# Will this change to a Trainium2 kernel pass its check?

The kernel runs 3 model parts in a row (jina, sd15, granite350) on the 8 cores of one Trainium2 chip. It is written with Tile and Bass and kept as a source tree under src/, which a build step joins into one file. The check builds it, runs it in the instruction-level simulator with the race detector on, and compares the outputs with a reference. The source before the change passes.

## The change

~~~diff
--- a/src/jina/qkv.py
+++ b/src/jina/qkv.py
@@ -4,10 +4,7 @@
 ACT, ALU = mybir.ActivationFunctionType, mybir.AluOpType
 def project(k):
     t, ps, c = k.jina, k.ps, k.const
-    used = (
-        *t.x, t.x_t, t.wk, t.wq, t.wc, t.k_ab, t.kq_c, *t.q, c.eye, c.ones, c.raw[0], c.vec[0], c.slope_row,
-        ps.P0, ps.P1, ps.b4, ps.b5, ps.b7,
-    )
+    used = (*t.x, t.x_t, t.wk, t.wq, t.k_ab, *t.q[:2], c.eye, c.ones, c.raw[0], c.vec[0], c.slope_row, ps.P0, ps.b4, ps.b5, ps.b7)
     with Section(k, "j_qkv", *used) as s:
         left = _turn(k, s, 0, None)
         for i in range(6):
@@ -18,27 +15,29 @@
                 k.pe.wait_ge(s.ACT, turned[0])
                 k.pe.wait_ge(s.DVE, turned[1])
             at = slice(128 * i, 128 * i + 128)
-            for bank, w in ((ps.P0, t.wk), (ps.P1, t.wc)):
-                last = mm.acc(k, bank[:, at], ((w[:, f, :], t.x_t[:, f, at]) for f in range(6)))
-            n = s.pe(last)
-            if i == 1:
+            n = s.pe(mm.acc(k, ps.P0[:, at], ((t.wk[:, f, :], t.x_t[:, f, at]) for f in range(6))))
+            if i == 3:
                 _columns(k, s)
-            if i == 3:
                 _leave(k, s, n, 0, 512)
         mine = bass.ds(k.pe_parity * 384, 384)
         q = s.pe(mm.acc(k, ps.b4[:, 0:384], ((t.wq[:, f, :], t.x_t[:, f, mine]) for f in range(6))))
-        a = _leave(k, s, n, 512, 768)
-        bias = lambda i, rows: vectors.column(k, "jina_b_q", i)[rows]
+        _leave(k, s, n, 512, 768)
         k.dve.wait_ge(s.PE, q)
         for h, rows in enumerate((slice(0, 64), slice(64, 128))):
-            s.dve(k.dve.tensor_scalar(out=t.q[h][rows, :], in0=ps.b4[rows, 0:384], scalar1=bias(0, rows), scalar2=0.125, op0=ALU.add, op1=ALU.mult))
-        k.act.wait_ge(s.ACT, a)
-        s.act(k.act.activation(out=t.q[2][0:64, :], in_=ps.P1[64:128, 0:768], func=ACT.Identity, bias=c.vec[0][0:64, 6:7], scale=0.125))
-def values(k):
-    t, ps = k.jina, k.ps
-    banks = (ps.b6, ps.b7, ps.b5)
-    with Section(k, "j_values", t.x_t, t.wv, t.v, *banks) as s:
-        for i, bank in enumerate(banks):
+            bias = vectors.column(k, "jina_b_q", 0)[rows]
+            s.dve(k.dve.tensor_scalar(out=t.q[h][rows, :], in0=ps.b4[rows, 0:384], scalar1=bias, scalar2=0.125, op0=ALU.add, op1=ALU.mult))
+def third(k):
+    t, ps, vec = k.jina, k.ps, k.const.vec[0]
+    with Section(k, "j_third", t.x_t, t.wc, t.wv, t.kq_c, t.q[2], t.v, vec, ps.b4, ps.b5, ps.b6, ps.b7) as s:
+        for bank, a, b in ((ps.b6, 0, 512), (ps.b7, 512, 768)):
+            n = s.pe(mm.acc(k, bank[:, 0 : b - a], ((t.wc[:, f, :], t.x_t[:, f, a:b]) for f in range(6))))
+            k.act.wait_ge(s.PE, n)
+            s.act(k.act.activation(out=t.kq_c[:, a:b], in_=bank[:, 0 : b - a], func=ACT.Identity, bias=vectors.column(k, "jina_b_k", 1)))
+            q = dict(in_=bank[64:128, 0 : b - a], func=ACT.Identity, bias=vec[0:64, 6:7], scale=0.125)
+            left = s.act(k.act.activation(out=t.q[2][0:64, a:b], **q))
+        for i, bank in enumerate((ps.b4, ps.b5, ps.b6)):
+            if i == 2:
+                k.pe.wait_ge(s.ACT, left)
             for j in range(2):
                 block = slice(128 * (2 * i + j), 128 * (2 * i + j) + 128)
                 last = mm.acc(k, bank[:, 192 * j : 192 * j + 192], ((t.x_t[:, f, block], t.wv[:, f, :]) for f in range(6)))
@@ -54,7 +53,7 @@
     s.dve(k.dve.tensor_scalar(out=c.vec[0][:, 6:8], in0=bank[:, 1:3], scalar1=0.125, scalar2=None, op0=ALU.mult))
     d = s.dve(k.dve.tensor_scalar(out=slope[:], in0=bank[:, 8:11], scalar1=-1.0, scalar2=None, op0=ALU.mult))
     s.out(s.DVE, d, slope)
-    k.pe.wait_ge(s.DVE, d)
+    k.dve.wait_ge(s.DVE, d)
 def _turn(k, s, i, left):
     t, ps = k.jina, k.ps
     if left:
@@ -74,9 +73,7 @@
             d = s.dve(k.dve.tensor_copy(out=t.x_t[:, 4:6, at], in_=src))
     return a, d
 def _leave(k, s, n, lo, hi):
-    t, ps = k.jina, k.ps
+    t = k.jina
     k.dve.wait_ge(s.PE, n)
-    s.dve(k.dve.tensor_scalar(out=t.k_ab[:, lo:hi], in0=ps.P0[:, lo:hi], scalar1=vectors.column(k, "jina_b_k", 0), scalar2=None, op0=ALU.add))
-    k.act.wait_ge(s.PE, n)
-    return s.act(k.act.activation(out=t.kq_c[:, lo:hi], in_=ps.P1[:, lo:hi], func=ACT.Identity, bias=vectors.column(k, "jina_b_k", 1)))
+    s.dve(k.dve.tensor_scalar(out=t.k_ab[:, lo:hi], in0=k.ps.P0[:, lo:hi], scalar1=vectors.column(k, "jina_b_k", 0), scalar2=None, op0=ALU.add))
 
--- a/src/schedule.py
+++ b/src/schedule.py
@@ -61,7 +61,6 @@
     s_load.cross(k, None)
     j_qkv.project(k)
     j_attend.biases(k)
-    vectors.make(k, 1, ps.b7)
 def _keys(k):
     next(k.keys)
 def _drip(k, n):
@@ -80,7 +79,7 @@
         if n >= 2:
             j_attend.leave(k, u[n - 2])
         if n == 0:
-            j_qkv.values(k)
+            j_qkv.third(k)
         if n == 7:
             g_load.past_keys(k, 0, token.drop(k))
         if 1 <= n < 10:
@@ -95,6 +94,7 @@
     crit, rest = t.crit, t.rest
     k.keys = g_keys.drip(k)
     _attention(k)
+    vectors.make(k, 1, ps.b6)
     j_mixer.own_rows(k)
     j_mixer.project(k, crit)
     _norm(k, j_mixer.job(k, crit, "a"), lambda: warm(k, ps.P1, 3, 512))
@@ -184,12 +184,11 @@
     norm.rms(k, g_project.job(k, "m"))
     exchange.gather(k, every, t.h[:].rearrange(FLAT))
     norm.finish(k, j_mixer.job(k, rest, "m"))
+    rows_out.turn(k, rest.y_t, rest.y, 6, 64, ps.P0)
+    rows_out.send(k, "j_rest", rest.y, 64, 768, k.outs[0][256:768, :])
     ffn.table(k, ffn.TANH)
-    warm(k, ps.b7, 3)
     ffn.whole(k, g_feed.net(k), (ps.P1, ps.b6, ps.b7), ((ps.b6[:], 0), (ps.b7[:], 0)))
     exchange.scatter(k, sums, every)
-    rows_out.turn(k, rest.y_t, rest.y, 6, 64, ps.P0)
-    rows_out.send(k, "j_rest", rest.y, 64, 768, k.outs[0][256:768, :])
     g_feed.total(k)
     rows_out.turn(k, t.y_t, t.y, 8, 16, ps.P1)
     rows_out.send(k, "g", t.y, 16, 1024, k.outs[2][:, :], parity=False, stream=None)
~~~

## Review

The diff rewrites project, replaces values by third, and turns the wait after the slope tile's write from k.pe to k.dve. In lines 1 to 80 of src/jina/qkv.py before the change, which accesses did the old waits order, and what does the function with the slope tile read and write?

~~~text
$ cat -n src/jina/qkv.py | sed -n '1,80p'
1	from concourse import bass, mybir
2	from src.common import mm, vectors
3	from src.common.section import Section
4	ACT, ALU = mybir.ActivationFunctionType, mybir.AluOpType
5	def project(k):
6	    t, ps, c = k.jina, k.ps, k.const
7	    used = (
8	        *t.x, t.x_t, t.wk, t.wq, t.wc, t.k_ab, t.kq_c, *t.q, c.eye, c.ones, c.raw[0], c.vec[0], c.slope_row,
9	        ps.P0, ps.P1, ps.b4, ps.b5, ps.b7,
10	    )
11	    with Section(k, "j_qkv", *used) as s:
12	        left = _turn(k, s, 0, None)
13	        for i in range(6):
14	            turned = left
15	            if i < 5:
16	                left = _turn(k, s, i + 1, turned)
17	            else:
18	                k.pe.wait_ge(s.ACT, turned[0])
19	                k.pe.wait_ge(s.DVE, turned[1])
20	            at = slice(128 * i, 128 * i + 128)
21	            for bank, w in ((ps.P0, t.wk), (ps.P1, t.wc)):
22	                last = mm.acc(k, bank[:, at], ((w[:, f, :], t.x_t[:, f, at]) for f in range(6)))
23	            n = s.pe(last)
24	            if i == 1:
25	                _columns(k, s)
26	            if i == 3:
27	                _leave(k, s, n, 0, 512)
28	        mine = bass.ds(k.pe_parity * 384, 384)
29	        q = s.pe(mm.acc(k, ps.b4[:, 0:384], ((t.wq[:, f, :], t.x_t[:, f, mine]) for f in range(6))))
30	        a = _leave(k, s, n, 512, 768)
31	        bias = lambda i, rows: vectors.column(k, "jina_b_q", i)[rows]
32	        k.dve.wait_ge(s.PE, q)
33	        for h, rows in enumerate((slice(0, 64), slice(64, 128))):
34	            s.dve(k.dve.tensor_scalar(out=t.q[h][rows, :], in0=ps.b4[rows, 0:384], scalar1=bias(0, rows), scalar2=0.125, op0=ALU.add, op1=ALU.mult))
35	        k.act.wait_ge(s.ACT, a)
36	        s.act(k.act.activation(out=t.q[2][0:64, :], in_=ps.P1[64:128, 0:768], func=ACT.Identity, bias=c.vec[0][0:64, 6:7], scale=0.125))
37	def values(k):
38	    t, ps = k.jina, k.ps
39	    banks = (ps.b6, ps.b7, ps.b5)
40	    with Section(k, "j_values", t.x_t, t.wv, t.v, *banks) as s:
41	        for i, bank in enumerate(banks):
42	            for j in range(2):
43	                block = slice(128 * (2 * i + j), 128 * (2 * i + j) + 128)
44	                last = mm.acc(k, bank[:, 192 * j : 192 * j + 192], ((t.x_t[:, f, block], t.wv[:, f, :]) for f in range(6)))
45	            n = s.pe(last)
46	            k.act.wait_ge(s.PE, n)
47	            s.act(k.act.copy(out=t.v[:, 384 * i : 384 * i + 384], in_=bank[:, 0:384]))
48	def _columns(k, s):
49	    c, bank, slope = k.const, k.ps.b7, k.jina.slope
50	    mm.turn(k, bank[:, 0:8], c.raw[0][:], c.eye[:, 0:8])
51	    n = s.pe(k.pe.matmul(bank[:, 8:11], lhsT=c.ones[0:1, :], rhs=c.slope_row[:], start=True, stop=True))
52	    k.dve.wait_ge(s.PE, n)
53	    s.dve(k.dve.tensor_copy(out=c.vec[0][:, 0:6], in_=bank[:, 0:6]))
54	    s.dve(k.dve.tensor_scalar(out=c.vec[0][:, 6:8], in0=bank[:, 1:3], scalar1=0.125, scalar2=None, op0=ALU.mult))
55	    d = s.dve(k.dve.tensor_scalar(out=slope[:], in0=bank[:, 8:11], scalar1=-1.0, scalar2=None, op0=ALU.mult))
56	    s.out(s.DVE, d, slope)
57	    k.pe.wait_ge(s.DVE, d)
58	def _turn(k, s, i, left):
59	    t, ps = k.jina, k.ps
60	    if left:
61	        k.pe.wait_ge(s.ACT, left[0])
62	        k.pe.wait_ge(s.DVE, left[1])
63	    at = slice(128 * i, 128 * i + 128)
64	    for bank, first, count in ((ps.b4, 0, 4), (ps.b5, 4, 2)):
65	        for f in range(count):
66	            last = mm.turn(k, bank[:, 128 * f : 128 * f + 128], t.x[i][:, 128 * (first + f) : 128 * (first + f) + 128], k.const.eye[:])
67	        n = s.pe(last)
68	        src = bank[:, 0 : 128 * count].rearrange("p (f r) -> p f r", f=count)
69	        if first == 0:
70	            k.act.wait_ge(s.PE, n)
71	            a = s.act(k.act.copy(out=t.x_t[:, 0:4, at], in_=src))
72	        else:
73	            k.dve.wait_ge(s.PE, n)
74	            d = s.dve(k.dve.tensor_copy(out=t.x_t[:, 4:6, at], in_=src))
75	    return a, d
76	def _leave(k, s, n, lo, hi):
77	    t, ps = k.jina, k.ps
78	    k.dve.wait_ge(s.PE, n)
79	    s.dve(k.dve.tensor_scalar(out=t.k_ab[:, lo:hi], in0=ps.P0[:, lo:hi], scalar1=vectors.column(k, "jina_b_k", 0), scalar2=None, op0=ALU.add))
80	    k.act.wait_ge(s.PE, n)
~~~

Those lines showed that line 57 made PE wait for the DVE writes of vec[0] and slope, so the ACT bias reads behind n were ordered through PE; the slope is published by s.out. In the diff's second file, src/schedule.py, around its first three hunks: where do third and vectors.make lie among their neighbours?

~~~text
$ cat -n src/schedule.py | sed -n '28,107p'
28	    k.jina = j_plan.place(k.arena)
29	    k.sd15 = s_plan.place(k.arena, k.jina)
30	    k.granite = g_plan.place(k.arena, k.jina)
31	    k.vec_rows = vectors.table(jina.HEAD_VECTORS, jina.VECTORS, sd15.VECTORS + granite.VECTORS)
32	    with tc.manual_schedule():
33	        _begin(k)
34	        _jina(k)
35	        _sd15(k)
36	        _granite(k)
37	def _norm(k, job, gap):
38	    norm.center(k, job)
39	    gap()
40	    norm.finish(k, job)
41	def _begin(k):
42	    name = lambda layer: [n for n, _ in layer]
43	    t, ps = k.jina, k.ps
44	    consts.make(k)
45	    j_attend.gaps(k)
46	    j_load.keys(k)
47	    j_load.positions(k)
48	    vectors.load(k, name(jina.HEAD_VECTORS), "sp")
49	    j_load.others(k)
50	    ffn.table(k, ffn.LOGS)
51	    k.pe_parity, k.pool_parity = (e.snap(e.partition_id() & 1) for e in (k.pe, k.pool))
52	    for view in (t.q[0][64:128], t.q[1][0:64], t.q[2][64:128], t.v[:, 1152:1216], t.wo_c[64:128], k.sd15.wcq[:, :, 640:688], t.crit.mix[:], t.rest.mix[:]):
53	        k.pool.memset(view, 0.0)
54	    vectors.load(k, name(jina.VECTORS), "sp")
55	    k.pid = k.sp.partition_id()
56	    j_load.own(k)
57	    s_load.memory(k)
58	    s_load.own(k, None)
59	    vectors.load(k, name(sd15.VECTORS + granite.VECTORS), "sp")
60	    g_keys.shift_table(k)
61	    s_load.cross(k, None)
62	    j_qkv.project(k)
63	    j_attend.biases(k)
64	    vectors.make(k, 1, ps.b7)
65	def _keys(k):
66	    next(k.keys)
67	def _drip(k, n):
68	    for _ in range(n):
69	        next(k.drip, None)
70	def _attention(k):
71	    crit, rest = k.jina.crit, k.jina.rest
72	    u = j_attend.units(crit, 0) + j_attend.units(rest, 3)
73	    pair = (k.ps.P0, k.ps.P1)
74	    j_attend.scores(k, u[0], pair[0])
75	    for n in range(11):
76	        if n < 8:
77	            j_attend.scores(k, u[n + 1], pair[(n + 1) % 2])
78	        if n < 9:
79	            j_attend.weigh(k, u[n], pair[n % 2])
80	        if n >= 2:
81	            j_attend.leave(k, u[n - 2])
82	        if n == 0:
83	            j_qkv.values(k)
84	        if n == 7:
85	            g_load.past_keys(k, 0, token.drop(k))
86	        if 1 <= n < 10:
87	            j_attend.invert(k, u[n - 1])
88	            j_attend.turn(k, u[n - 1])
89	        if n >= 2:
90	            j_attend.mix(k, u[n - 2])
91	        if n == 4:
92	            exchange.scatter(k, crit.mix_in[:], crit.mix[:])
93	def _jina(k):
94	    t, ps = k.jina, k.ps
95	    crit, rest = t.crit, t.rest
96	    k.keys = g_keys.drip(k)
97	    _attention(k)
98	    j_mixer.own_rows(k)
99	    j_mixer.project(k, crit)
100	    _norm(k, j_mixer.job(k, crit, "a"), lambda: warm(k, ps.P1, 3, 512))
101	    exchange.gather(k, crit.all[:], crit.x1_b[:].rearrange(FLAT))
102	    exchange.scatter(k, rest.mix_in[:], rest.mix[:], "side")
103	    ffn.table(k, ffn.TANH)
104	    j_mixer.add_bias(k, crit)
105	    _keys(k), _keys(k), warm(k, ps.P0, 3)
106	    there = token.new(k)
107	    banks = (ps.b7[:], 0), (ps.P1[:, 0:512], 0), (ps.P1[:, 512:1024], 1)
~~~

Those lines showed scores of u[0] and u[1] and weigh of u[0] ahead of values, and vectors.make(k, 1, ps.b7) at line 64. Open hazards: vec[0] or slope read unordered by ACT or DVE; kq_c, q[2], v read before third; vec[1] read before its new place; b4 to b7 shared with attention; the moved rest rows. For units, scores and biases in j_attend: which heads and banks come first, and who reads slope?

~~~text
$ cat -n src/jina/attend.py | sed -n '1,80p'
1	from types import SimpleNamespace
2	from concourse import bass, mybir
3	from src.common import mm, vectors
4	from src.common.section import Section
5	ACT, ALU = mybir.ActivationFunctionType, mybir.AluOpType
6	def gaps(k):
7	    gap = k.jina.gap
8	    with Section(k, "j_gaps", gap) as s:
9	        n = s.pool(k.pool.iota(gap[:], [[1, 3], [2, 640]], base=-513, channel_multiplier=-2, allow_small_or_imprecise_dtypes=True))
10	        k.dve.wait_ge(s.POOL, n)
11	        s.dve(k.dve.scalar_tensor_tensor(out=gap[:], in0=gap[:], scalar=-1.0, in1=gap[:], op0=ALU.mult, op1=ALU.max))
12	def biases(k):
13	    t = k.jina
14	    gap = t.gap[:, bass.ds(1 - k.pool_parity, 2), :]
15	    with Section(k, "j_bias", t.gap, t.slope) as s:
16	        for c in range(3):
17	            n = s.pool(k.pool.tensor_scalar(out=t.bias[c][:], in0=gap, scalar1=t.slope[:, c : c + 1], scalar2=None, op0=ALU.mult))
18	            s.out(s.POOL, n, t.bias[c])
19	def window(slot):
20	    return slice(256 - 128 * slot, 640 - 128 * slot)
21	def units(p, first):
22	    return [
23	        SimpleNamespace(p=p, i=i, slot=slot, c=c, b=(first + 3 * i + c) % 3, d=(first + 3 * i + c) % 2)
24	        for i, slot in enumerate(p.part.slots) for c in range(3)
25	    ]
26	def scores(k, u, bank):
27	    t = k.jina
28	    q, key = t.q[u.c], t.kq_c if u.c == 2 else t.k_ab
29	    cols = bass.ds(k.pe_parity * 384 + 128 * u.slot, 128) if u.c == 2 else slice(128 * u.slot, 128 * u.slot + 128)
30	    with Section(k, "j_scores", q, key, bank) as s:
31	        for lo, hi in ((0, 512), (512, 768)):
32	            last = k.pe.matmul(bank[:, lo:hi], lhsT=q[:, cols], rhs=key[:, lo:hi], start=True, stop=True)
33	        s.pe(last)
34	def weigh(k, u, bank):
35	    t, b = k.jina, u.b
36	    both = lambda ap: ap.rearrange("p (a j) -> p a j", a=2)
37	    with Section(k, "j_weigh", t.bias[u.c], t.s[b], t.low[b]) as s:
38	        d = s.dve(k.dve.tensor_tensor_reduce(
39	            out=both(t.s[b][:]), in0=both(bank[:, 0:768]), in1=t.bias[u.c][:, :, window(u.slot)],
40	            scale=-1.0, scalar=3.0e38, op0=ALU.add, op1=ALU.min, accum_out=t.low[b][:],
41	        ))
42	        s.out(s.DVE, d, bank)
43	        k.act.wait_ge(s.DVE, d)
44	        a = s.act(k.act.activation(out=t.p[b][:], in_=t.s[b][:], func=ACT.Exp, bias=t.low[b][:], scale=-1.0, accum_out=t.sum[b][:]))
45	        s.out(s.ACT, a, t.p[b], t.sum[b])
46	def invert(k, u):
47	    t, b, diag = k.jina, u.b, k.jina.diag[u.d]
48	    with Section(k, "j_invert", t.sum[b], t.inv[b], diag, k.const.eye) as s:
49	        d = s.dve(k.dve.reciprocal(out=t.inv[b][:], in_=t.sum[b][:]))
50	        k.dve.wait_ge(s.DVE, d)
51	        s.dve(k.dve.tensor_scalar(out=diag[:], in0=k.const.eye[:], scalar1=t.inv[b][:], scalar2=None, op0=ALU.mult))
52	def turn(k, u):
53	    t, b, b4, b5, pt, diag = k.jina, u.b, k.ps.b4, k.ps.b5, k.jina.pt[u.d][0], k.jina.diag[u.d]
54	    with Section(k, "j_turn", pt, b4) as s:
55	        at = lambda j: slice(128 * j, 128 * j + 128)
56	        for j in range(4):
57	            last = mm.turn(k, b4[:, at(j)], t.p[b][:, at(j)], diag[:])
58	        n = s.pe(last)
59	        k.act.wait_ge(s.PE, n)
60	        s.act(k.act.copy(out=pt[:], in_=b4[:]))
61	        for j in range(2):
62	            last = mm.turn(k, b5[:, at(j)], t.p[b][:, at(4 + j)], diag[:])
63	        s.out(s.PE, s.pe(last), t.p[b], diag, b5)
64	def leave(k, u):
65	    pt, b5 = k.jina.pt[u.d][1], k.ps.b5
66	    with Section(k, "j_leave", pt, b5) as s:
67	        s.dve(k.dve.tensor_copy(out=pt[:], in_=b5[:, 0:256]))
68	def mix(k, u):
69	    t, p, pt, half = k.jina, u.p, k.jina.pt[u.d], u.p.part.half
70	    bank, at, first = ((k.ps.b7, 0, 0), (k.ps.b7, 128, 0), (k.ps.b6, 0, 128))[u.c]
71	    with Section(k, "j_mix", t.v, bank, *([k.const.vec[0], p.mix] if u.c else [])) as s:
72	        v = lambda j: t.v[:, 192 * j + first : 192 * j + first + 128]
73	        turned = [pt[j // 4][:, 128 * (j % 4) : 128 * (j % 4) + 128] for j in range(6)]
74	        n = s.pe(mm.acc(k, bank[:, at : at + 128], ((v(j), turned[j]) for j in range(6))))
75	        s.out(s.PE, n, *pt)
76	        if u.c == 0:
77	            return
78	        blocks = 128 // half
79	        dst = p.mix[:, blocks * u.i : blocks * (u.i + 1), :]
80	        k.act.wait_ge(s.PE, n)
~~~

The order of lines 62 to 64 and 74 to 90 of src/schedule.py is known. Which lines of src/common/section.py define the methods of the class named in src/jina/qkv.py line 3?

~~~text
$ grep -rnE 'def |class |wait_ge|then_inc|clear' src/common/section.py
1:class Section:
2:    def __init__(self, k, name, *used):
6:    def __enter__(self):
9:    def __exit__(self, kind, *rest):
14:    def out(self, sem, count, *tensors):
16:    def _count(self, sem, inst):
17:        inst.then_inc(sem, 1)
20:    def pe(self, inst):
22:    def act(self, inst):
24:    def dve(self, inst):
26:    def pool(self, inst):
~~~

In src/jina/attend.py units order the heads c 0, 1, 2, so kq_c and q[2] are first read by scores of u[2] at n 1, after third, and v by mix at n 2; biases reads slope on POOL. The grep gave no wait in Section itself. How do lines 1 to 40 of src/common/section.py order a block and its tiles?

~~~text
$ cat -n src/common/section.py | sed -n '1,40p'
1	class Section:
2	    def __init__(self, k, name, *used):
3	        self.used, self.ended, self.done, self.total = used, [], {}, {}
4	        self.PE, self.ACT, self.DVE, self.POOL = k.sems
5	        self._body = k.tc.tile_critical(name=name, done=self.done)
6	    def __enter__(self):
7	        self._body.__enter__()
8	        return self
9	    def __exit__(self, kind, *rest):
10	        if kind is None:
11	            for sem, n in self.total.items():
12	                self.done.setdefault((sem, n), []).extend(t[:] for t in self.used)
13	        return self._body.__exit__(kind, *rest)
14	    def out(self, sem, count, *tensors):
15	        self.done.setdefault((sem, count), []).extend(t[:] for t in tensors)
16	    def _count(self, sem, inst):
17	        inst.then_inc(sem, 1)
18	        self.total[sem] = self.total.get(sem, 0) + 1
19	        return self.total[sem]
20	    def pe(self, inst):
21	        return self._count(self.PE, inst)
22	    def act(self, inst):
23	        return self._count(self.ACT, inst)
24	    def dve(self, inst):
25	        return self._count(self.DVE, inst)
26	    def pool(self, inst):
27	        return self._count(self.POOL, inst)
~~~

The places of third, vectors.make and the rest rows are known from src/schedule.py and the diff, but not who else touches their tiles. Over the whole of src/, which lines name vectors, vec, raw, slope or rest.y?

~~~text
$ grep -rnE 'vectors\.(make|column|load)|\.vec\[|\.raw\[|vec_rows|slope|rest\.y|y_t\b|\.vec\b' src
src/schedule.py:31:    k.vec_rows = vectors.table(jina.HEAD_VECTORS, jina.VECTORS, sd15.VECTORS + granite.VECTORS)
src/schedule.py:48:    vectors.load(k, name(jina.HEAD_VECTORS), "sp")
src/schedule.py:54:    vectors.load(k, name(jina.VECTORS), "sp")
src/schedule.py:59:    vectors.load(k, name(sd15.VECTORS + granite.VECTORS), "sp")
src/schedule.py:64:    vectors.make(k, 1, ps.b7)
src/schedule.py:113:    vectors.make(k, 2, ps.b4)
src/schedule.py:123:    _norm(k, s_own.first_job(k, crit.y_t), turn)
src/schedule.py:129:    s_own.residual(k, crit.y_t)
src/schedule.py:151:    rows_out.turn(k, crit.y_t, crit.y, 6, 32, ps.P0)
src/schedule.py:171:    g_project.start(k, k.sd15.y_t)
src/schedule.py:181:    rows_out.turn(k, k.sd15.y_t, k.sd15.y, 5, 32, ps.P0)
src/schedule.py:191:    rows_out.turn(k, rest.y_t, rest.y, 6, 64, ps.P0)
src/schedule.py:192:    rows_out.send(k, "j_rest", rest.y, 64, 768, k.outs[0][256:768, :])
src/schedule.py:194:    rows_out.turn(k, t.y_t, t.y, 8, 16, ps.P1)
src/common/norm.py:18:        s.dve(k.dve.tensor_tensor(out=t.w[:], in0=t.c[:], in1=vectors.columns(k, j.gain, j.tiles, j.n), op=ALU.mult))
src/common/norm.py:36:            d = s.dve(k.dve.tensor_tensor(out=out, in0=t.c[:], in1=vectors.columns(k, j.bias, j.tiles, j.n), op=ALU.add))
src/common/norm.py:45:        d = s.dve(k.dve.tensor_tensor(out=t.w[:], in0=j.z, in1=vectors.columns(k, j.gain, j.tiles, j.n), op=ALU.mult))
src/common/rows_out.py:4:def turn(k, y_t, y, tiles, rows, bank):
src/common/rows_out.py:5:    with Section(k, "rows", y_t, y, bank, k.const.eye) as s:
src/common/rows_out.py:7:            last = mm.turn(k, bank[0:rows, 128 * m : 128 * m + 128], y_t[:, m, :], k.const.eye[:])
src/common/consts.py:11:    c.slope_row = r.place("slope_row", [1, 3])
src/common/consts.py:14:    c.vec = [r.place(f"vec{i}", [128, n], F32) for i, n in enumerate((8, 128, 128))]
src/common/vectors.py:16:        tile, at, widths = k.vec_rows[name]
src/common/vectors.py:17:        raw, src, done = k.const.raw[tile], k.ins[name], 0
src/common/vectors.py:29:    with Section(k, "vectors", c.raw[tile], c.eye, c.vec[tile], bank) as s:
src/common/vectors.py:30:        cols = c.vec[tile].shape[1]
src/common/vectors.py:31:        n = s.pe(mm.turn(k, bank[:, 0:cols], c.raw[tile][:], c.eye[:, 0:cols]))
src/common/vectors.py:33:        s.act(k.act.copy(out=c.vec[tile][:], in_=bank[:, 0:cols]))
src/common/vectors.py:35:    return k.const.vec[k.vec_rows[name][0]]
src/common/vectors.py:37:    tile, at, _ = k.vec_rows[name]
src/common/vectors.py:38:    return k.const.vec[tile][0:rows, at + i : at + i + 1]
src/common/vectors.py:40:    tile, at, _ = k.vec_rows[name]
src/common/vectors.py:41:    return k.const.vec[tile][:, at : at + count].unsqueeze(2).to_broadcast([128, count, n])
src/common/ffn.py:19:    bias = vectors.column(k, f"{net.name}_b_gate", m, w)
src/common/ffn.py:35:    d = s.dve(k.dve.scalar_tensor_tensor(out=q, in0=up[0:w], scalar=vectors.column(k, f"{net.name}_b_up", m, w), in1=g, op0=ALU.add, op1=ALU.mult))
src/jina/config.py:7:    "jina_slope": (HEADS4,),
src/jina/plan.py:25:    t.slope = r.place("j_slope", [128, 3], F32)
src/jina/plan.py:43:    p.y_t = r.place(f"j_y_t_{n}", [128, TILES, rows])
src/jina/mixer.py:11:    with Section(k, "j_own", t.xo, t.xo_t, bank, eye, k.const.vec[1]) as s:
src/jina/mixer.py:22:                out=t.xo_t[:, tiles], in0=bank[:, 0:288].rearrange("p (m r) -> p m r", m=3), in1=vectors.columns(k, "jina_b_o", TILES, 96)[:, tiles], op=ALU.add
(72 lines in all)
~~~

Section publishes every listed tile at the final counts of its block, and s.out at a given count; vec[1] is listed by the block at src/jina/mixer.py line 11. The grep also pointed to placements in src/jina/plan.py. Third keeps wc, x_t and vec[0] alive past scores and weigh: which tiles in src/jina/plan.py share their bytes, above all wc, kq_c, q, s, p and bias?

~~~text
$ cat -n src/jina/plan.py | sed -n '1,75p'
1	from types import SimpleNamespace
2	from src.common.arena import F32
3	from src.jina.config import CRIT, D, HIDDEN, REST, TILES
4	def place(arena):
5	    t = SimpleNamespace(crit=SimpleNamespace(part=CRIT), rest=SimpleNamespace(part=REST))
6	    _attention(t, arena.region("jina_attn"))
7	    w = arena.region("jina_weights")
8	    t.wo_ab, t.wo_c = (w.place(f"j_wo_{x}", [128, 4, D]) for x in ("ab", "c"))
9	    t.w_gate, t.w_up = (w.place(f"j_w_{x}", [128, TILES, HIDDEN]) for x in ("gate", "up"))
10	    t.w_down = w.place("j_w_down", [128, HIDDEN // 128, D])
11	    r = arena.region("jina_rows")
12	    for p in (t.crit, t.rest):
13	        _rows(p, r)
14	        _feed(p, r)
15	    t.gap = arena.region("jina_rows", t.crit.scratch).place("j_gap", [128, 3, 640], F32)
16	    t.xo = r.place("j_xo", [96, D])
17	    t.xo_t = r.place("j_xo_t", [128, TILES, 96], F32)
18	    t.y_s = r.place("s_y", [32, 640])
19	    return t
20	def _attention(t, r):
21	    t.x = [r.place(f"j_x{i}", [128, D]) for i in range(6)]
22	    t.x_t = r.place("j_x_t", [128, TILES, D])
23	    t.wk, t.wq, t.wc = (r.place(f"j_w{x}", [128, TILES, 128]) for x in "kqc")
24	    t.wv = r.place("j_wv", [128, TILES, 192])
25	    t.slope = r.place("j_slope", [128, 3], F32)
26	    t.bias = [r.place(f"j_bias{c}", [128, 2, 640], F32) for c in range(3)]
27	    t.k_ab, t.kq_c = r.place("j_k_ab", [128, D]), r.place("j_kq_c", [128, D])
28	    t.q = [r.place("j_q_a", [128, 384]), r.place("j_q_b", [128, 384]), r.place("j_q_c", [128, D])]
29	    t.v = r.place("j_v", [128, 6 * 192 + 64])
30	    t.s = [r.place(f"j_s{i}", [128, D], F32) for i in range(3)]
31	    t.p = [r.place(f"j_p{i}", [128, D]) for i in range(3)]
32	    t.pt = [(r.place(f"j_pt{i}", [128, 512]), r.place(f"j_pt_b{i}", [128, 256])) for i in range(2)]
33	    t.diag = [r.place(f"j_diag{i}", [128, 128]) for i in range(2)]
34	    t.low, t.sum, t.inv = ([r.place(f"j_{x}{i}", [128, 1], F32) for i in range(3)] for x in ("low", "sum", "inv"))
35	def _rows(p, r):
36	    n, rows = p.part.name, p.part.rows
37	    p.mix = r.place(f"j_mix_{n}", [128, 8, rows])
38	    p.mix_in = r.place(f"j_mix_in_{n}", [128, 8, rows])
39	    p.x1 = r.place(f"j_x1_{n}", [128, TILES, rows], F32)
40	    p.x1_b = r.place(f"j_x1_b_{n}", [128, TILES, rows])
41	    p.all = r.place(f"j_all_{n}", [128, 8, TILES * rows])
42	    p.sums = r.place(f"j_sums_{n}", [128, 8, TILES * rows])
43	    p.y_t = r.place(f"j_y_t_{n}", [128, TILES, rows])
44	    p.y = r.place(f"j_y_{n}", [rows, D])
45	    p.z, p.c, p.w = (r.place(f"j_{x}_{n}", [128, TILES, rows], F32) for x in "zcw")
46	    p.z_b, p.q = (r.place(f"j_{x}_{n}", [128, TILES, rows]) for x in ("z_b", "q"))
47	    p.r = r.place(f"j_r_{n}", [128, 2, rows], F32)
48	def _feed(p, r):
49	    n, rows = p.part.name, p.part.count
50	    p.scratch = r.used
51	    p.big = [[r.place(f"j_f{i}{j}_{n}", [128, rows], F32) for i in range(3)] for j in range(2 if rows == 256 else 1)]
52	    p.hid = [r.place(f"j_hid{m}_{n}", [128, rows]) for m in range(3)]
~~~

Placement of c.slope_row and c.vec was pointed out at src/common/consts.py lines 11 and 14, and vectors.make now comes after attention. Does any line of src/common/consts.py place raw[1] and vec[1] on bytes that others take over?

~~~text
$ cat -n src/common/consts.py | sed -n '1,50p'
1	from types import SimpleNamespace
2	import numpy as np
3	from concourse import mybir
4	from src.common.arena import F32
5	from src.common.section import Section
6	ALU = mybir.AluOpType
7	def place(arena):
8	    r = arena.consts
9	    c = SimpleNamespace()
10	    c.eye, c.ones = r.place("eye", [128, 128]), r.place("ones", [128, 128])
11	    c.slope_row = r.place("slope_row", [1, 3])
12	    c.eps = {e: r.place(f"eps{e}", [128, 1], F32) for e in (1e-05, 1e-06)}
13	    c.raw = [r.place(f"vec_raw{i}", [128, 128]) for i in range(3)]
14	    c.vec = [r.place(f"vec{i}", [128, n], F32) for i, n in enumerate((8, 128, 128))]
15	    return c
16	def make(k):
17	    c, ramp = k.const, k.granite.shift
18	    with Section(k, "consts", *c.eps.values()) as s:
19	        d = s.dve(k.dve.memset(c.ones[:], 1.0))
20	        s.out(s.DVE, d, c.ones)
21	        n = s.pool(k.pool.iota(ramp[:], [[1, 128]], base=0, channel_multiplier=-1, allow_small_or_imprecise_dtypes=True))
22	        for t in c.raw:
23	            d = s.dve(k.dve.memset(t[:], 0.0))
24	            s.out(s.DVE, d, t)
25	        k.dve.wait_ge(s.POOL, n)
26	        d = s.dve(k.dve.tensor_scalar(out=c.eye[:], in0=ramp[:], scalar1=0.0, scalar2=None, op0=ALU.is_equal))
27	        s.out(s.DVE, d, c.eye, ramp)
28	        for e, t in c.eps.items():
29	            s.dve(k.dve.memset(t[:], e))
~~~

Those lines showed wc, x_t, wv, kq_c, s, p and bias placed one after another in one region, and raw[1] and vec[1] in the consts region; the banks were not shown. Section passes a name and done to tile_critical, so entry waits are decided in the library. Where is tile_critical defined?

~~~text
$ grep -rnE tile_critical lib/concourse
(library or docs, not printed)
~~~

The moved rest rows are still open. The diff's last hunk moves rows_out.turn and send of rest ahead of ffn.whole and drops a warm on b7. Which lines of src/schedule.py stand around that place, and which blocks use P0, rest.y_t and rest.y before and after?

~~~text
$ cat -n src/schedule.py | sed -n '145,200p'
145	    s_cross.scores(k)
146	    drip(1)()
147	    s_cross.values(k)
148	    s_cross.project(k)
149	    _norm(k, s_cross.job(k, "m"), turn)
150	    exchange.gather(k, every, t.h[:].rearrange(FLAT))
151	    rows_out.turn(k, crit.y_t, crit.y, 6, 32, ps.P0)
152	    rows_out.send(k, "j_crit", crit.y, 32, 768, k.outs[0][0:256, :])
153	    ffn.table(k, ffn.TANH)
154	    s_cross.add_bias(k, "sd15_b_down")
155	    j_mixer.add_bias(k, rest)
156	    drip(2)()
157	    there = token.new(k)
158	    ffn.whole(k, s_feed.net(k), (ps.P1, ps.b6, ps.b7), ((ps.b7[:], 0), (ps.P1[:, 0:512], 0), (ps.P1[:, 512:1024], 1)), there)
159	    g_load.past_values(k, 0, 3, there)
160	    exchange.scatter(k, sums, every)
161	    ffn.table(k, ffn.LOGS)
162	    g_keys.rotation(k)
163	    drip(6)()
164	    exchange.scatter(k, rest.sums[:], rest.all[:], "side")
165	    s_feed.total(k)
166	    g_load.past_values(k, 3, 4, token.drop(k))
167	    g_load.weights(k, ("gate", "up", "down"), None)
168	def _granite(k):
169	    t, ps, rest, crit = k.granite, k.ps, k.jina.rest, k.jina.crit
170	    every, sums = t.all[:, :, 0:128], t.sums[:, :, 0:128]
171	    g_project.start(k, k.sd15.y_t)
172	    norm.rms(k, g_project.job(k, "a"))
173	    _keys(k)
174	    g_project.project(k)
175	    _keys(k)
176	    g_attend.scores(k)
177	    j_mixer.total(k, rest)
178	    g_attend.weights(k)
179	    norm.center(k, j_mixer.job(k, rest, "m"))
180	    g_attend.values(k)
181	    rows_out.turn(k, k.sd15.y_t, k.sd15.y, 5, 32, ps.P0)
182	    rows_out.send(k, "s", k.sd15.y, 32, 640, k.outs[1][:, :])
183	    g_feed.out_project(k)
184	    norm.rms(k, g_project.job(k, "m"))
185	    exchange.gather(k, every, t.h[:].rearrange(FLAT))
186	    norm.finish(k, j_mixer.job(k, rest, "m"))
187	    ffn.table(k, ffn.TANH)
188	    warm(k, ps.b7, 3)
189	    ffn.whole(k, g_feed.net(k), (ps.P1, ps.b6, ps.b7), ((ps.b6[:], 0), (ps.b7[:], 0)))
190	    exchange.scatter(k, sums, every)
191	    rows_out.turn(k, rest.y_t, rest.y, 6, 64, ps.P0)
192	    rows_out.send(k, "j_rest", rest.y, 64, 768, k.outs[0][256:768, :])
193	    g_feed.total(k)
194	    rows_out.turn(k, t.y_t, t.y, 8, 16, ps.P1)
195	    rows_out.send(k, "g", t.y, 16, 1024, k.outs[2][:, :], parity=False, stream=None)
~~~

Lines 150 to 158 show the crit rows turned between a gather and ffn.whole; the moved rest rows stand after norm.finish at line 186, with P1, b6 and b7 passed to ffn.whole. The grep pointed to the definition at lib/concourse/tile_rust.pyi line 849. What do its lines say of done?

~~~text
$ cat -n lib/concourse/tile_rust.pyi | sed -n '849,925p'
(library or docs, not printed)
~~~

Those lines gave the signature with done mapping a semaphore and count to access patterns, and did not show the entry waits or how counts restart. vec[0], written on DVE in project and read on ACT in third, depends on that. Which lines of docs say what done promises a later reader?

~~~text
$ grep -rnE 'done=|`done`|tile_critical|[Cc]ritical (body|section)' docs
(library or docs, not printed)
~~~

The grep pointed to docs/trainium-docs/programming-models/02-tile.md lines 118 to 160: the instructions of one body get no waits on one another from Tile, counts start at its entry, and tiles listed under several keys are finished only when all are reached. The exact entry wait per engine was not read. Does the changed kernel pass the check?

## Verdict

1. The change moves wc, kq_c and q[2] from project to third, _columns from i 1 to i 3, vectors.make(k, 1) behind attention onto b6, and the rest rows ahead of ffn.whole.
2. Weightiest risk: qkv.py line 57 held PE until vec[0] was written, so ACT and DVE, waiting for later PE counts, read it ordered. Now DVE waits for its own count d directly before _leave's bias read, and project has no ACT reader of vec[0] left. Third lists vec[0]; project lists it at its final counts (section.py 11-12), so Tile likely orders third's ACT reads. slope keeps s.out at d for biases on POOL.
3. Inside third, ACT waits n for b6 and b7; PE waits left before it rewrites b6. b4 and b5 are fresh, and their v copies wait n.
4. attend.py 21-33 and 68-74, and schedule.py 74-90: kq_c and q[2] are first read by u[2] at n 1, v by mix at n 2, both after third.
5. plan.py 21-34 places wc apart from s, p and bias in its region; the plans of sd15 and granite were not read.
6. consts.py 13-14 keeps raw[1] and vec[1] in consts; the reader seen, own_rows (mixer.py 11), follows make. The usage list was cut at 40 of 72 lines, so this stays partly open.
7. The rest rows follow norm.finish; ffn.whole is handed P1, b6 and b7. The send's queue was not read and is open, though crit rows stand likewise at lines 150-158.

Forecast: passes.

## The check

~~~text
tile_stack_jina_sd15_granite350.py: 36 modules, 1520 lines
Relative error of output 0 in the simulator: 3.979e-03
Relative error of output 1 in the simulator: 7.113e-03
Relative error of output 2 in the simulator: 7.384e-03
1 passed
~~~

## What the pass rests on

The run answered yes: one test passed, with output errors from 3.979e-03 to 7.384e-03. Line 57's replacement wait now stands between DVE's writes of vec[0] in _columns and DVE's bias reads in _leave, and Tile does not make the instructions of one body wait for one another. With that wait taken away, does the race detector report the read of vec[0]?

The wait k.dve.wait_ge(s.DVE, d) at the end of _columns orders the DVE writes of c.vec[0], through the in-order counts up to d, ahead of the first _leave, whose tensor_scalar reads a vec[0] column as scalar1 on DVE. The waits left there, on PE counts, say nothing about those writes, because the n of the first _leave is counted before the matmuls of _columns, whose results the writes copy. Issue order on one engine alone is likely not taken as completion, so without the wait the read of vec[0] should be a data race inside j_qkv.

~~~diff
--- a/src/jina/qkv.py
+++ b/src/jina/qkv.py
@@ -53,7 +53,6 @@
     s.dve(k.dve.tensor_scalar(out=c.vec[0][:, 6:8], in0=bank[:, 1:3], scalar1=0.125, scalar2=None, op0=ALU.mult))
     d = s.dve(k.dve.tensor_scalar(out=slope[:], in0=bank[:, 8:11], scalar1=-1.0, scalar2=None, op0=ALU.mult))
     s.out(s.DVE, d, slope)
-    k.dve.wait_ge(s.DVE, d)
 def _turn(k, s, i, left):
     t, ps = k.jina, k.ps
     if left:
~~~

The build likely passes, and the run likely stops with a RaceCondition on DVE between the write of vec0 in _columns and the bias read of the first _leave in j_qkv.

~~~text
tile_stack_jina_sd15_granite350.py: 36 modules, 1519 lines
E   concourse.bass_interp.WorkerRaceCondition: Worker process crashed during simulation: 1 (exit code 1), 2 (exit code 1), 3 (exit code 1), 4 (exit code 1), 5 (exit code 1), 6 (exit code 1), 7 (exit code 1), 8 (exit code 1)
E   Worker 1 raised bass_rust.RaceCondition: Single-core race (core 0)
E   READ(timed_kernel/vec0_102) without proper synchronization with prior op WRITE(timed_kernel/vec0_102) which is DVE instruction #14, but this READ is only synchronized with DVE instructions through #12.
E   Prior Instruction I-537 : DVE TensorCopy wait:S[pe_count]>=15 out=[dt.float32@timed_kernel/vec0_102_set:[[8, 128], [1, 6]]] in=[dt.float32@b7_set:[[512, 128], [1, 6]]]  update:S[dve_count]++1 layer=timed_kernel
E   Current Instruction I-541 : DVE TensorScalarPtr wait:S[pe_count]>=14 out=[dt.bfloat16@timed_kernel/j_k_ab_120_set:[[768, 128], [1, 512]]] in=[dt.float32@P0_set:[[1024, 128], [1, 512]], dt.float32@timed_kernel/vec0_102_set+2:[[8, 128], [1, 1]]] op0=AluOpType.add reverse0=False op1=AluOpType.bypass reverse1=False apply_transpose=False is_tensor_scalar_addr=False is_scalar_tensor_tensor=False is_tensor_tensor_scan=False negate_second_output=False  update:S[dve_count]++1 layer=timed_kernel
E   Prior WRITE AP: PhysicalAccessPattern(ap=[[8, 128], [1, 6]], offset=0, dtype=dt.float32, dynamic_ap_info=None, memref='timed_kernel/vec0_102', memsetref='timed_kernel/vec0_102_set', shape_register=None, bass_ap=None)
E   Current READ AP: PhysicalAccessPattern(ap=[[8, 128], [1, 1]], offset=2, dtype=dt.float32, dynamic_ap_info=None, memref='timed_kernel/vec0_102', memsetref='timed_kernel/vec0_102_set', shape_register=None, bass_ap=None)
E   Shadow view of prior WRITE:134
E   Shadow view of current READ:156
E   Prior Instruction Traceback:
E     File "test_sim_stack_jina_sd15_granite350.py", line 1161, in test_tile_stack_jina_sd15_granite350
E       _rtest()
E     File "test_sim_stack_jina_sd15_granite350.py", line 867, in test_tile_stack_jina_sd15_granite350
E       _ret = tile_stack_jina_sd15_granite350_kernel(tc, ins, outs)
E     File "src/main.py:8, in tile_stack_jina_sd15_granite350_kernel
E       schedule__run(tc, ins, outs)
E     File "src/schedule.py:33, in schedule__run
E       schedule___begin(k)
E     File "src/schedule.py:62, in schedule___begin
E       jina_qkv__project(k)
E     File "src/jina/qkv.py:20, in jina_qkv__project
E       jina_qkv___columns(k, s)
E     File "src/jina/qkv.py:52, in jina_qkv___columns
E       s.dve(k.dve.tensor_copy(out=c.vec[0][:, 0:6], in_=bank[:, 0:6]))
E   Current Instruction Traceback:
E     File "test_sim_stack_jina_sd15_granite350.py", line 1161, in test_tile_stack_jina_sd15_granite350
E       _rtest()
E     File "test_sim_stack_jina_sd15_granite350.py", line 867, in test_tile_stack_jina_sd15_granite350
E       _ret = tile_stack_jina_sd15_granite350_kernel(tc, ins, outs)
E     File "src/main.py:8, in tile_stack_jina_sd15_granite350_kernel
E       schedule__run(tc, ins, outs)
E     File "src/schedule.py:33, in schedule__run
E       schedule___begin(k)
E     File "src/schedule.py:62, in schedule___begin
E       jina_qkv__project(k)
E     File "src/jina/qkv.py:21, in jina_qkv__project
E       jina_qkv___leave(k, s, n, 0, 512)
E     File "src/jina/qkv.py:77, in jina_qkv___leave
E       s.dve(k.dve.tensor_scalar(out=t.k_ab[:, lo:hi], in0=k.ps.P0[:, lo:hi], scalar1=common_vectors__column(k, "jina_b_k", 0), scalar2=None, op0=jina_qkv__ALU.add))
E   caused by RuntimeError: in instruction I-541: OpDebugInfo(OpDebugInfoData { op_name: None, tensorizer_id: None, filename: Some("tile_stack_jina_sd15_granite350.py"), lineno: Some(1035), bass_funcname: Some("jina_qkv___leave"), kernel_name: Some("test_tile_stack_jina_sd15_granite350:timed_kernel"), 
E   (The other workers' errors are in this exception's `raised`, and on stderr.)
1 failed
~~~

## Why

In src/jina/qkv.py, `_columns` writes `vec[0]` on DVE, and the first `_leave` then reads a bias column of it, also on DVE. In the changed kernel `k.dve.wait_ge(s.DVE, d)` stands between the two, and the check passed. There the only other wait in `_leave` is for `n`, counted before the matmuls of `_columns`. With that line alone removed, worker 1 raised a RaceCondition: the read I-541, waiting for `pe_count` 14, was synchronized with DVE only through #12, while the write I-537 was #14. The runs do not isolate `third`, the moved `vectors.make` or the moved rest rows.

In these versions the first `_leave`'s bias read held behind a wait for `d`, through PE and a later `n` before the change and directly on DVE after it, and raced with neither, though one engine writes and reads.

Read before the verdict: src/jina/qkv.py:1-80, src/schedule.py:28-107, src/jina/attend.py:1-80, src/common/section.py:1-40, src/jina/plan.py:1-75, src/common/consts.py:1-50, src/schedule.py:145-200, lib/concourse/tile_rust.pyi:849-925.
